# Will this change to a Trainium2 kernel pass its check?

The kernel runs 4 model parts in a row (lintf, samvit, mingru, tinystar) on the 8 cores of one Trainium2 chip. It is written with Tile and Bass and kept as a source tree under src/, which a build step joins into one file. The check builds it, runs it in the instruction-level simulator with the race detector on, and compares the outputs with a reference. The source before the change passes.

## The change

~~~diff
--- a/src/common/stream.py
+++ b/src/common/stream.py
@@ -1,7 +1,7 @@
 from src.common.isa import F32
 from src.common.lanes import Mark
 RING = 32
-IN_FLIGHT = 1_100_000
+IN_FLIGHT = 4_000_000
 LARGE = 60_000
 class Batch:
     def __init__(self, name, loads, queue="sync"):
--- a/src/lintf/loads.py
+++ b/src/lintf/loads.py
@@ -17,7 +17,7 @@
     up, down = tiled(i("w_mup")), i("w_mdown").rearrange("(k p) n -> p k n", p=128)
     ups = [Batch(f"l.up{k}", [(t("l.up")[:, k, :], up[:, k, :])]) for k in range(4)]
     vec = wide_loads([i(n) for n in C.WIDE_M], t("l.wide_m")) + tall_loads([i("b_mup")], t("l.tall"))
-    out += [ups[0], Batch("l.vec", vec), Batch("l.rows2", rows[3:]), *ups[1:]]
+    out += [Batch("l.vec", vec), Batch("l.rows2", rows[3:]), *ups]
     out += [Batch(f"l.down{c}", pieces(t("l.down"), down, 8 * c, 8 * c + 8, 4)) for c in range(2)]
     return out
 
--- a/src/lintf/mix.py
+++ b/src/lintf/mix.py
@@ -46,11 +46,10 @@
     b = p.act.after(high).copy(t("l.mT")[:, 2:4, :], src(3))
     p.bank[2].free, p.bank[3].free = a, b
     return [a, b]
-def stage(p, k, states, idle):
+def stage(p, k, states):
     q = queries(p, k)
     residual(p)
-    idle(p)
-    spin(p, 4, 3)
+    spin(p, 4, 5)
     state = summed(p, states)
     mT = ratio(p, q, state)
     return chain(p, p.bank[RESIDUAL].ap, rows_by(p.t("l.mT"), p.t("l.wo"), ALL), [mT, p.stream.mark("l.wo")], part="next")
--- a/src/schedule.py
+++ b/src/schedule.py
@@ -29,14 +29,12 @@
     first, second = s_loads.batches(p, core)
     m_own, m_late = m_loads.batches(p)
     vec, kn, vn, t_first, t_late = t_loads.batches(p, core)
-    p.stream.add_first(first[:2] + m_own[:1] + [vec])
-    for batches in (first[2:], second, m_own[1:], [kn], m_late, t_first, [vn], t_late):
+    for batches in (first, second, m_own[:1], [vec], m_own[1:], [kn], m_late, t_first, [vn], t_late):
         p.stream.add(batches)
 def ahead(p):
-    s_attend.ahead(p)
     m_scan.ahead(p)
     t_query.ahead(p)
-    p.dve.after(p.stream.mark("t.vec")).tensor_scalar(p.t("t.eighth"), p.t("t.rows")[0:2, :], 0.125, None, ALU.mult)
+    p.dve.tensor_scalar(p.t("t.eighth"), p.t("t.rows")[0:2, :], 0.125, None, ALU.mult)
 def run(tc, ins, outs):
     with ExitStack() as stack, tc.manual_schedule():
         p = Program(tc, ins, outs, PLAN, stack)
@@ -45,20 +43,20 @@
         side = nc.vector.snap(nc.vector.partition_id() // 4)
         p.gathered = slots.gathered(p)
         with p.section("lintf"):
-            p.stream.through("l.up0")
+            p.stream.through("l.rows2")
             core = nc.sync.partition_id()
             fill(p, core)
-            p.stream.through("t.vec")
             consts.make(p)
             nc.gpsimd.remote_dma_hostgen_rebase()
             k, mine = l_attend.stage(p)
             states = exchange.gather(p, "states", t("l.states"), t("l.mine").rearrange("p j f -> p (j f)"), mine)
-            p.stream.through("l.down1", after=states.here)
-            y = l_mlp.stage(p, l_mix.stage(p, k, states, ahead))
+            p.stream.through("s.rows", after=states.here)
+            y = l_mlp.stage(p, l_mix.stage(p, k, states))
             warm.spin(p, 0, 10)
             rows = exchange.swap(p, "rows", t("l.pair")[:, 0, :], t("l.pair")[:, 1, :], y)
             p.stream.through("s.far", after=rows.here)
         with p.section("samvit"):
+            s_attend.ahead(p)
             s_attend.prepare(p)
             qk, v = s_attend.stage(p, side)
             m_windows.prepare(p)
@@ -71,6 +69,7 @@
             p.stream.through("m.gate", after=halves.here)
         with p.section("mingru"):
             p.act.engine.preload_act_table(FN.Silu)
+            ahead(p)
             piece, y1 = m_windows.stage(p, None)
             pieces = exchange.gather(p, "pieces", t("m.pieces"), t("m.piece").rearrange("p k r -> p (k r)"), piece)
             p.stream.through("m.up", after=pieces.here)
~~~

## Review

The change alters src/common/stream.py, src/lintf/loads.py, src/lintf/mix.py and src/schedule.py. What is the order of stream.add, stream.through and the ahead calls in src/schedule.py before the change?

~~~text
$ cat -n src/schedule.py | sed -n '1,80p'
1	from contextlib import ExitStack
2	from src.common import consts, exchange, outputs, slots, warm
3	from src.common.isa import ALU, FN
4	from src.common.program import Program
5	from src.lintf import attend as l_attend
6	from src.lintf import loads as l_loads
7	from src.lintf import mix as l_mix
8	from src.lintf import mlp as l_mlp
9	from src.lintf import plan as l_plan
10	from src.mingru import loads as m_loads
11	from src.mingru import mlp as m_mlp
12	from src.mingru import plan as m_plan
13	from src.mingru import scan as m_scan
14	from src.mingru import windows as m_windows
15	from src.samvit import attend as s_attend
16	from src.samvit import loads as s_loads
17	from src.samvit import mlp as s_mlp
18	from src.samvit import plan as s_plan
19	from src.samvit import scores as s_scores
20	from src.tinystar import attend as t_attend
21	from src.tinystar import keys as t_keys
22	from src.tinystar import loads as t_loads
23	from src.tinystar import mlp as t_mlp
24	from src.tinystar import plan as t_plan
25	from src.tinystar import query as t_query
26	from src.tinystar import total as t_total
27	PLAN = [*consts.PLAN, *slots.PLAN, *l_plan.PLAN, *s_plan.PLAN, *m_plan.PLAN, *t_plan.PLAN]
28	def fill(p, core):
29	    first, second = s_loads.batches(p, core)
30	    m_own, m_late = m_loads.batches(p)
31	    vec, kn, vn, t_first, t_late = t_loads.batches(p, core)
32	    p.stream.add_first(first[:2] + m_own[:1] + [vec])
33	    for batches in (first[2:], second, m_own[1:], [kn], m_late, t_first, [vn], t_late):
34	        p.stream.add(batches)
35	def ahead(p):
36	    s_attend.ahead(p)
37	    m_scan.ahead(p)
38	    t_query.ahead(p)
39	    p.dve.after(p.stream.mark("t.vec")).tensor_scalar(p.t("t.eighth"), p.t("t.rows")[0:2, :], 0.125, None, ALU.mult)
40	def run(tc, ins, outs):
41	    with ExitStack() as stack, tc.manual_schedule():
42	        p = Program(tc, ins, outs, PLAN, stack)
43	        t, nc = p.t, p.nc
44	        p.stream.add(l_loads.batches(p))
45	        side = nc.vector.snap(nc.vector.partition_id() // 4)
46	        p.gathered = slots.gathered(p)
47	        with p.section("lintf"):
48	            p.stream.through("l.up0")
49	            core = nc.sync.partition_id()
50	            fill(p, core)
51	            p.stream.through("t.vec")
52	            consts.make(p)
53	            nc.gpsimd.remote_dma_hostgen_rebase()
54	            k, mine = l_attend.stage(p)
55	            states = exchange.gather(p, "states", t("l.states"), t("l.mine").rearrange("p j f -> p (j f)"), mine)
56	            p.stream.through("l.down1", after=states.here)
57	            y = l_mlp.stage(p, l_mix.stage(p, k, states, ahead))
58	            warm.spin(p, 0, 10)
59	            rows = exchange.swap(p, "rows", t("l.pair")[:, 0, :], t("l.pair")[:, 1, :], y)
60	            p.stream.through("s.far", after=rows.here)
61	        with p.section("samvit"):
62	            s_attend.prepare(p)
63	            qk, v = s_attend.stage(p, side)
64	            m_windows.prepare(p)
65	            mT = s_scores.stage(p, qk, v)
66	            heads = exchange.swap(p, "heads", t("s.other"), t("s.mT").rearrange("p j r -> p (j r)"), mT)
67	            p.stream.through("s.down1", after=heads.here)
68	            s_mlp.early(p, mT)
69	            part = s_mlp.stage(p, heads)
70	            halves = exchange.scatter(p, "halves", t("s.halves"), t("s.part"), part, "R (m S j) c -> S (R m j) c", m=4, j=4)
71	            p.stream.through("m.gate", after=halves.here)
72	        with p.section("mingru"):
73	            p.act.engine.preload_act_table(FN.Silu)
74	            piece, y1 = m_windows.stage(p, None)
75	            pieces = exchange.gather(p, "pieces", t("m.pieces"), t("m.piece").rearrange("p k r -> p (k r)"), piece)
76	            p.stream.through("m.up", after=pieces.here)
77	            t_keys.turn(p, range(0, 12), (4, 5, 6, 7), t_keys.double(p))
78	            warm.spin(p, 1, 7)
79	            g = m_scan.stage(p, pieces)
80	            trail = exchange.scatter(p, "trail", t("m.gT"), t("m.g"), g)
~~~

Before the change, lines 32 and 39 use add_first and a wait on t.vec, and ahead runs inside lintf; the changed line for t.eighth has no explicit wait. What do add_first, through, mark and IN_FLIGHT do in src/common/stream.py?

~~~text
$ cat -n src/common/stream.py | sed -n '1,80p'
1	from src.common.isa import F32
2	from src.common.lanes import Mark
3	RING = 32
4	IN_FLIGHT = 1_100_000
5	LARGE = 60_000
6	class Batch:
7	    def __init__(self, name, loads, queue="sync"):
8	        self.name, self.loads, self.queue = name, loads, queue
9	class Stream:
10	    def __init__(self, program):
11	        self.nc = program.nc
12	        self.ring = [program.tc.alloc_semaphore(f"load{i}") for i in range(RING)]
13	        self.order, self.issued = [], 0
14	        self.begin()
15	    def begin(self):
16	        self.count, self.live, self.done, self.flying = [0] * RING, {}, [], []
17	    def add(self, batches):
18	        self.order += batches
19	    def add_first(self, batches):
20	        self.order[:0] = batches
21	    def through(self, name, after=None):
22	        self.hold(after)
23	        while True:
24	            batch = self.order.pop(0)
25	            self.issue(batch)
26	            if batch.name == name:
27	                return
28	    def hold(self, mark):
29	        if mark is not None:
30	            self.nc.sync.wait_ge(mark.sem, mark.count)
31	    def issue(self, batch):
32	        large = size_of(batch.loads[0][0]) >= LARGE
33	        groups = [[load] for load in batch.loads] if large else [batch.loads]
34	        self.live[batch.name] = [self.load(group, getattr(self.nc, batch.queue)) for group in groups]
35	    def load(self, loads, engine):
36	        slot = self.issued % RING
37	        self.issued += 1
38	        if self.count[slot]:
39	            engine.wait_ge(self.ring[slot], self.count[slot])
40	        self.count[slot] += 16 * len(loads)
41	        mark = Mark(self.ring[slot], self.count[slot])
42	        if engine is self.nc.sync:
43	            self.make_room(sum(size_of(dst) for dst, _ in loads), mark)
44	        for dst, src in loads:
45	            engine.dma_start(out=dst, in_=src).then_inc(self.ring[slot], 16)
46	        self.done += [(mark, dst) for dst, _ in loads]
47	        return mark
48	    def make_room(self, size, mark):
49	        while self.flying and sum(n for n, _ in self.flying) + size > IN_FLIGHT:
50	            _, oldest = self.flying.pop(0)
51	            self.nc.sync.wait_ge(oldest.sem, oldest.count)
52	        self.flying.append((size, mark))
53	    def mark(self, *names):
54	        return [self.live.get(n) for n in names]
55	    def finish(self, done):
56	        for mark, ap in self.done:
57	            t = ap.tensor
58	            done.setdefault((mark.sem, mark.count), []).append(t[tuple(slice(None) for _ in t.shape)])
59	def size_of(ap):
60	    n = 4 if ap.dtype == F32 else 2
61	    for k in ap.shape:
62	        n *= k
63	    return n
~~~

Lines 3, 12 and 35 to 52 show a ring of 32 semaphores with 16 per load, a slot wait on reuse, and make_room adding sync waits above IN_FLIGHT. begin at line 15 resets counts and live marks. Where does the program call begin and finish?

~~~text
$ cat -n src/common/program.py | sed -n '1,80p'
1	from contextlib import contextmanager
2	from src.common.arena import Arena
3	from src.common.lanes import EPOCH, Lane
4	from src.common.stream import Stream
5	class Bank:
6	    def __init__(self, ap):
7	        self.ap, self.free = ap, None
8	class Program:
9	    def __init__(self, tc, ins, outs, plan, stack):
10	        self.tc, self.nc = tc, tc.nc
11	        nc = tc.nc
12	        self.ins = {k: v[tuple(slice(None) for _ in v.shape)] for k, v in ins.items()}
13	        self.outs = [v[:, :] for v in outs]
14	        engines = dict(pe=nc.tensor, act=nc.scalar, dve=nc.vector, pool=nc.gpsimd)
15	        self.lanes = {k: Lane(k, e, tc.alloc_semaphore("lane_" + k)) for k, e in engines.items()}
16	        self.pe, self.act, self.dve, self.pool = (self.lanes[k] for k in engines)
17	        self.arena = Arena(tc, plan, stack)
18	        self.pairs = self.arena.pairs
19	        self.bank = [Bank(self.pairs[i // 2][:, i % 2, :]) for i in range(8)]
20	        self.stream = Stream(self)
21	        self.entered = False
22	    def t(self, name):
23	        return self.arena.ap(name)
24	    @contextmanager
25	    def section(self, name):
26	        done = {}
27	        EPOCH[0] += 1
28	        with self.tc.tile_critical(name=name, done=done):
29	            for lane in self.lanes.values():
30	                lane.begin()
31	            for bank in self.bank:
32	                bank.free = None
33	            self.stream.begin()
34	            self.finished, self.foreign = {}, []
35	            yield
36	            self.stream.finish(done)
37	            for sem, count, ap in self.foreign:
38	                done.setdefault((sem, count), []).append(whole(ap))
39	            for lane in self.lanes.values():
40	                assert lane.covered, f"{name}: the last instructions of {lane.name} raise nothing"
41	                if lane.count:
42	                    late = [whole(a) for n, a in lane.touched.items() if n not in self.finished]
43	                    done.setdefault((lane.sem, lane.count), []).extend(late)
44	            for tensor, mark in self.finished.values():
45	                done.setdefault((mark.sem, mark.count), []).append(tensor)
46	    def finish(self, ap, mark):
47	        self.finished[ap.tensor.name] = (whole(ap), mark)
48	def whole(ap):
49	    t = ap.tensor
50	    return t[tuple(slice(None) for _ in t.shape)]
~~~

Lines 24 to 45 of program.py show that each section is one tile_critical whose done map carries the stream marks and lane counts, so marks vanish between sections. Which waits does a Lane add through after, and does it skip None marks, in lanes.py?

~~~text
$ cat -n src/common/lanes.py | sed -n '1,80p'
1	EPOCH = [0]
2	class Mark:
3	    def __init__(self, sem, count):
4	        self.sem, self.count, self.epoch = sem, count, EPOCH[0]
5	class Quiet:
6	    def __init__(self, lane):
7	        self.lane = lane
8	    def __getattr__(self, op):
9	        return lambda *args, **how: self.lane.issue(op, False, args, how)
10	class Lane:
11	    def __init__(self, name, engine, sem):
12	        self.name, self.engine, self.sem = name, engine, sem
13	        self.quiet = Quiet(self)
14	        self.begin()
15	    def begin(self):
16	        self.count, self.covered, self.seen, self.touched = 0, True, {}, {}
17	    def after(self, *marks):
18	        for m in marks:
19	            if isinstance(m, (list, tuple)):
20	                self.after(*m)
21	            elif m is not None and m.epoch == EPOCH[0] and self.seen.get(id(m.sem), 0) < m.count:
22	                self.engine.wait_ge(m.sem, m.count)
23	                self.seen[id(m.sem)] = m.count
24	        return self
25	    def issue(self, op, marked, args, how):
26	        for a in (*args, *how.values()):
27	            tensor = getattr(a, "tensor", None)
28	            if tensor is not None and tensor.name not in self.touched:
29	                self.touched[tensor.name] = a
30	        inst = getattr(self.engine, op)(*args, **how)
31	        self.covered = marked
32	        if not marked:
33	            return None
34	        inst.then_inc(self.sem, 1)
35	        self.count += 1
36	        return Mark(self.sem, self.count)
37	    def __getattr__(self, op):
38	        return lambda *args, **how: self.issue(op, True, args, how)
~~~

Lanes lines 17 to 24 skip None and other-epoch marks. The stream names named in schedule.py are issued from the batch lists. Which batches, destinations and queues does src/mingru/loads.py list in the own and late groups?

~~~text
$ cat -n src/mingru/loads.py | sed -n '1,60p'
1	from src.common.stream import Batch
2	from src.common.vectors import pieces, tall_loads, tiled
3	from src.mingru import config as C
4	def batches(p):
5	    i, t = (lambda n: p.ins["mingru_" + n]), p.t
6	    plain = lambda name, src: Batch("m." + name, pieces(t("m." + name), i(src).rearrange("(k p) n -> p k n", p=128), 0, i(src).shape[0] // 128, 4))
7	    split = lambda name, src: Batch("m." + name, pieces(t("m." + name), tiled(i(src)), 0, 4, 1))
8	    w = lambda name, src: Batch("m." + name, [(t("m." + name), tiled(i(src)))])
9	    row = lambda n: i(n).rearrange("(a n) -> a n", a=1)
10	    small = Batch("m.vec", tall_loads([i("b_u"), i("b_f")], t("m.vec")) + [
11	        (t("m.rows"), row("b_o")),
12	        (t("m.ga"), row("g_a").to_broadcast([C.OWN, C.WIDTH])),
13	        (t("m.gm"), row("g_m").to_broadcast([C.ROWS, C.WIDTH])),
14	    ])
15	    own = [small, w("wf", "w_f"), w("wu", "w_u"), w("wy", "w_y"), plain("wo", "w_o")]
16	    return own, [split("gate", "w_mgate"), split("up", "w_mup"), plain("down", "w_mdown")]
~~~

mingru/loads.py lines 15 and 16 put m.vec first in own and m.gate first in late, so the new order issues t.vec ahead of m.gate. The hazards are t.eighth losing its wait and the ahead steps sharing banks. Which m tiles does m_windows.prepare read, and with which waits?

~~~text
$ cat -n src/mingru/windows.py | sed -n '1,80p'
1	from src.common.isa import ALU, FN
2	from src.common.mm import chain
3	from src.common.turn import bf16, turn
4	from src.common.vectors import FOUR
5	from src.mingru import config as C
6	N = C.OWN
7	def prepare(p):
8	    t, ident = p.t, p.t("ident")
9	    p.pool.tensor_tensor(t("m.fold"), ident[:, 0:64], ident[:, 64:128], ALU.add)
10	    p.pool.tensor_copy(t("m.order")[:, 0 : C.CRIT], ident[:N, C.REST : C.ROWS])
11	    p.pool.tensor_copy(t("m.order")[:, C.CRIT : C.ROWS], ident[:N, 0 : C.REST])
12	def stage(p, halves):
13	    t, fold, src = p.t, p.t("m.fold"), p.t("s.halves")
14	    low, twin, high = p.bank[0], p.bank[1], p.bank[2]
15	    a = chain(p, low.ap[:N, :], [(fold, src[:, 0:512])], halves)
16	    b = chain(p, twin.ap[:N, :], [(fold, src[:, 0:512])])
17	    c = chain(p, high.ap[:N, 0:256], [(fold, src[:, 512:768])])
18	    y = p.dve.after(a).tensor_copy(t("m.y1")[:, 0:512], low.ap[:N, :])
19	    total, root = t("m.total")[:, 0:1], t("m.total")[:, 1:2]
20	    s = p.act.after(b).activation(t("m.junk"), twin.ap[:N, :], FN.Square, accum_out=total)
21	    s = p.dve.after(s).tensor_scalar(root, total, 1.0 / C.WIDTH, C.EPS, ALU.mult, ALU.add)
22	    s = p.pool.after(s).tensor_tensor(root, root, t("half")[:N, :], ALU.pow)
23	    xn = p.dve.after(y, s).scalar_tensor_tensor(t("m.xn"), t("m.y1")[:, 0:512], root, t("m.ga"), ALU.mult, ALU.mult)
24	    c = p.act.after(c).copy(t("m.y1")[:, 512:768], high.ap[:N, 0:256])
25	    (m,) = turn(p, t("m.xn"), (3,), (FOUR,), xn)
26	    turned = bf16(p.bank[3])[:, 0 : 4 * N].rearrange("p (k r) -> p k r", k=4)
27	    piece = p.dve.after(m).tensor_copy(t("m.piece"), turned[:, :, 0 : C.SENT])
28	    low.free, twin.free, high.free, p.bank[3].free = y, s, c, piece
29	    return piece, c
~~~

m_windows.prepare at lines 7 to 11 reads ident, so m.vec is not read there. Lines 14 to 17 of windows.py write banks 0, 1 and 2 with one mark, halves, and do not show a bank.free wait in this file. Now ahead runs in front of that: which banks and tiles does m_scan.ahead touch in src/mingru/scan.py?

~~~text
$ cat -n src/mingru/scan.py | sed -n '1,80p'
1	from src.common.isa import ALU, FN
2	from src.common.mm import chain
3	from src.common.vectors import columns
4	from src.mingru import config as C
5	def ahead(p):
6	    t = p.t
7	    m = columns(p, t("m.cols")[:, 0:2], [(t("m.vec"), [slice(0, 128)])], 2, p.stream.mark("m.vec"), p.act)
8	    p.pool.after(m).tensor_scalar(t("m.cols")[:, 2:3], t("m.cols")[:, 1:2], C.SHIFT, 0.5, ALU.add, ALU.mult)
9	def stage(p, pieces):
10	    t, cols = p.t, p.t("m.cols")
11	    f, u, y = (p.bank[b].ap[:, 0 : C.LENGTH] for b in (4, 5, 6))
12	    x = t("m.pieces").rearrange("p r (k m j) -> p k m r j", k=4, j=4)
13	    over = lambda w: [(w[:, k, :], x[:, k, 0:10, :, :]) for k in range(4)]
14	    mf, mu, my = chain(p, f, over(t("m.wf")), [pieces.there, p.stream.mark("m.wf", "m.wu", "m.wy"), [p.bank[b].free for b in (4, 5, 6)]]), chain(p, u, over(t("m.wu"))), chain(p, y, over(t("m.wy")))
15	    th, keep, feed, trail, side = (t("m." + n) for n in ("th", "keep", "feed", "trail", "side"))
16	    a = p.act.after(mf).activation(th, f, FN.Tanh, bias=cols[:, 2:3], scale=0.5)
17	    k = p.dve.after(a).tensor_scalar(keep, th, 0.5, 0.5, ALU.mult, ALU.add)
18	    b = p.pool.after(a).tensor_scalar(feed, th, -0.5, 0.5, ALU.mult, ALU.add)
19	    d = p.dve.after(mu, b).scalar_tensor_tensor(feed, u, cols[:, 0:1], feed, ALU.add, ALU.mult)
20	    s = p.act.after(my).activation(side, y, FN.Silu)
21	    d = p.dve.after(k, d).tensor_tensor_scan(trail, keep, feed, 0.0, ALU.mult, ALU.add)
22	    split = lambda x, first, n: x[:, first : first + 8 * n].rearrange("p (m s j) -> p s m j", s=8, j=4)
23	    for c, (dst, first, n) in enumerate(((slice(0, C.CRIT), 8 * C.REST, C.CRIT), (slice(C.CRIT, C.ROWS), 0, C.REST))):
24	        out = t("m.g")[:, :, dst].rearrange("p s (m j) -> p s m j", j=4)
25	        m = p.dve.after(d, s).tensor_tensor(out, split(trail, first, n), split(side, first, n), ALU.mult)
26	    return m
~~~

Lines 5 to 8 of scan.py write m.cols with columns on the act lane and then on the pool lane, and line 16 reads column 2 behind mf alone. What waits does columns, in src/common/vectors.py, place before it writes its bank, and what does it leave in bank.free?

~~~text
$ cat -n src/common/vectors.py | sed -n '1,50p'
1	from src.common.isa import BF16
2	def every(step, k, start=0):
3	    return slice(start + k, start + 128 * step, step)
4	FOUR = [every(4, k) for k in range(4)]
5	SIX = [every(6, k) for k in range(6)]
6	JOINED = FOUR + [every(2, k, 512) for k in range(2)]
7	REPEATED = FOUR + [every(2, k) for k in range(2)]
8	def tiled(src, joined=False):
9	    if joined:
10	        return [src[0:512, :].rearrange("(p k) n -> p k n", k=4), src[512:768, :].rearrange("(p k) n -> p k n", k=2)]
11	    return src.rearrange("(p k) n -> p k n", p=128)
12	def pieces(tile, src, first, last, step):
13	    return [(tile[:, k : k + step, :], src[:, k : k + step, :]) for k in range(first, last, step)]
14	def wide_loads(vectors, stack):
15	    return [(stack[i : i + 1, : v.shape[0]], v.rearrange("(a n) -> a n", a=1)) for i, v in enumerate(vectors)]
16	def tall_loads(vectors, stack):
17	    loads, at = [], 0
18	    for v in vectors:
19	        n = v.shape[0] // 128
20	        loads.append((stack[at : at + n, :], v.rearrange("(a n) -> a n", n=128)))
21	        at += n
22	    assert at == stack.shape[0]
23	    return loads
24	def columns(p, cols, parts, bank, ready, lane):
25	    dst = p.bank[bank].ap.bitcast(BF16)
26	    at, todo = 0, [(stack, s) for stack, slices in parts for s in slices]
27	    for i, (stack, s) in enumerate(todo):
28	        rows = stack.shape[0]
29	        step = rows + rows % 2
30	        lane_ = p.pe.after(ready, p.ident_ready, p.bank[bank].free)
31	        m = (lane_ if i == len(todo) - 1 else lane_.quiet).transpose(dst[:, at : at + rows], stack[:, s], p.t("ident")[:rows, :rows])
32	        at += step
33	    src = dst[:, 0:at]
34	    out = lane.after(m).copy(cols[:, 0:at], src) if lane is p.act else lane.after(m).tensor_copy(cols[:, 0:at], src)
35	    p.bank[bank].free = out
36	    return out
~~~

columns writes its bank on the tensor lane behind ready, ident_ready and bank.free, and leaves the act copy as bank[2].free for m.cols; windows.py line 17 then rewrites bank 2 in the same section with no mark. Which banks and waits does t_query.ahead in src/tinystar/query.py add between the two?

~~~text
$ cat -n src/tinystar/query.py | sed -n '1,70p'
1	from src.common.isa import ALU, FN
2	from src.common.mm import bias_col, bias_row, chain, cols_by, rows_by
3	from src.common.norm import centred, statistics
4	from src.common.turn import bf16
5	from src.common.vectors import JOINED, REPEATED, SIX, columns
6	from src.tinystar import config as C
7	B = C.SEQS
8	def ahead(p):
9	    t, pool = p.t, p.pool
10	    parts = [(t("t.wide"), JOINED), (t("t.wide"), SIX), (t("t.tall"), [slice(0, 128)])]
11	    columns(p, t("t.cols"), parts, 3, p.stream.mark("t.vec"), p.act)
12	    pool.tensor_copy(t("t.swap")[:, 0:64], t("ident")[:, 64:128])
13	    pool.tensor_copy(t("t.swap")[:, 64:128], t("ident")[:, 0:64])
14	    pool.after(p.stream.mark("t.vec")).tensor_copy(t("t.sel"), t("t.pick"))
15	def prepare(p):
16	    pool, t = p.pool, p.t
17	    p.act.engine.preload_act_table(FN.Exp)
18	    p.zeros = [pool.memset(t("t.qq"), 0.0), pool.memset(t("t.pr")[:, :, 1, 320:384], 0.0)]
19	def affine(p, out, src, tiles, gain, bias, mark):
20	    four = p.t("t.cols")[:, tiles : tiles + 24].rearrange("p (k v) -> p k v", v=4)
21	    column = lambda v: four[:, :, v : v + 1].to_broadcast([128, 6, B])
22	    m = p.dve.after(mark).tensor_tensor(p.t("t.hf"), src, column(gain), ALU.mult)
23	    return p.dve.after(m).tensor_tensor(out, p.t("t.hf"), column(bias), ALU.add)
24	def turned(p, xn, tiles, bank, mark):
25	    dst = bf16(p.bank[bank])[:, 0 : 6 * B]
26	    for n, s in enumerate(tiles):
27	        lane = p.pe.after(mark, p.bank[bank].free)
28	        m = (lane if n == 5 else lane.quiet).transpose(dst[:, n * B : n * B + B], xn[:, s], p.t("ident")[:B, :B])
29	    return m, dst.rearrange("p (k r) -> p k r", k=6)
30	def stage(p):
31	    t, cols = p.t, p.t("t.cols")
32	    x = t("m.y2")[:B, :]
33	    root = statistics(p, x, C.CHUNKS, t("stat"), t("mean"), t("root")[:, 0:1], C.EPS, None)
34	    xn = centred(p, t("t.xn")[:, 0:512], x, t("mean"), t("root")[:, 0:1], root)
35	    m, src = turned(p, t("t.xn")[:, 0:512], REPEATED, 0, xn)
36	    hT = affine(p, t("t.hT"), src, C.TILES_A, C.GAIN_A, C.BIAS_A, m)
37	    p.bank[0].free = hT
38	    p.doubled = p.dve.tensor_copy(t("t.wk")[:, :, 1, :], t("t.wk")[:, :, 0, :])
39	    p.stream.through("t.down", after=hT)
40	    q, qb = None, p.bank[1]
41	    for j in range(6):
42	        q = chain(p, qb.ap[:, j * B : j * B + B], cols_by(t("t.hT"), t("t.wq"), slice(j * 128, j * 128 + 128)), hT)
43	    out = qb.ap[:, 0 : 6 * B].rearrange("p (k r) -> p k r", k=6)
44	    bias = cols[:, C.BIAS_Q : C.BIAS_Q + 6].rearrange("p (k a) -> p k a", a=1).to_broadcast([128, 6, B])
45	    q = p.dve.after(q).tensor_tensor(t("t.hf"), out, bias, ALU.add)
46	    q = p.dve.after(q).tensor_scalar(t("t.qT"), t("t.hf"), C.SCALE, None, ALU.mult)
47	    s = chain(p, p.bank[0].ap[:, 0 : 6 * B], [(t("t.swap"), t("t.qT").rearrange("p k r -> p (k r)"))], [q, p.bank[0].free])
48	    swapped = p.bank[0].ap[:, 0 : 6 * B].rearrange("p (k r) -> p k r", k=6)
49	    marks = []
50	    for lo, even, odd in ((0, t("t.qT"), swapped), (64, swapped, t("t.qT"))):
51	        for first, src in ((0, even), (6, odd)):
52	            dst, part = t("t.qq")[lo : lo + 64, :, first : first + 6], src[lo : lo + 64, :, :].rearrange("p k r -> p r k")
53	            marks.append(p.act.after(s, p.zeros).copy(dst, part) if src is swapped else p.dve.after(s, p.zeros).tensor_copy(dst, part))
54	    p.bank[0].free = marks
55	    return marks, new_key(p, hT), new_rows(p, hT)
56	def new_key(p, hT):
57	    t, kb = p.t, p.bank[2]
58	    wk = t("t.wk").rearrange("p k a e -> p k (a e)")
59	    k = chain(p, kb.ap[:, 0:B], cols_by(t("t.hT"), wk, slice(0, 128)) + [bias_col(p, t("t.rows"), C.ROW_K, slice(0, 128), B)], [hT, p.doubled])
60	    kb.free = p.act.after(k).copy(t("t.kT")[64:128, :, 2, 64], kb.ap[64:128, 0:B])
61	    return kb.free
62	def new_rows(p, hT):
63	    t, vb = p.t, p.bank[3]
64	    steps = rows_by(t("t.hT"), t("t.wv"), slice(0, 64)) + [bias_row(p, t("t.rows"), C.ROW_V, slice(0, 64), B)]
65	    v = chain(p, vb.ap[:B, 0:64], steps, [hT, vb.free])
66	    vb.free = p.act.after(v).copy(t("t.vnew"), vb.ap[:B, 0:64])
67	    return vb.free
68	def new_values(p, v):
69	    t, marks = p.t, []
70	    for bank, seqs in ((0, range(0, 8)), (1, range(8, B))):
~~~

t_query.ahead writes bank 3 through columns with an act copy to t.cols, and adds no PE wait on the bank 2 copy to m.cols. The open point is now the rewrite of bank 2 by windows.py line 17 and of bank 3 by turn at line 25. Does chain in src/common/mm.py wait on a bank's free mark by itself?

~~~text
$ cat -n src/common/mm.py | sed -n '1,60p'
1	def chain(p, out, steps, ready=None, part=None):
2	    for i, (a, b, *marks) in enumerate(steps):
3	        last = i == len(steps) - 1
4	        lane = p.pe.after(ready, marks)
5	        m = (lane if last else lane.quiet).matmul(out, a, b, start=part != "next" and i == 0, stop=last, skip_group_check=part is not None)
6	    return m
7	def rows_by(xT, w, cols):
8	    return [(xT[:, k, :], w[:, k, cols]) for k in range(xT.shape[1])]
9	def cols_by(xT, w, cols):
10	    return [(w[:, k, cols], xT[:, k, :]) for k in range(xT.shape[1])]
11	def bias_row(p, stack, i, cols, rows):
12	    n = i + 1
13	    return (p.t("ident")[:n, i : i + 1].to_broadcast([n, rows]), stack[:n, cols])
14	def bias_col(p, stack, i, cols, rows):
15	    n = i + 1
16	    return (stack[:n, cols], p.t("ident")[:n, i : i + 1].to_broadcast([n, rows]))
~~~

chain in mm.py lines 1 to 6 waits on ready and step marks and not on bank.free, so windows.py line 17 gives bank 2 no wait on the m.cols copy. Next open side: s_attend.ahead now runs in samvit right in front of prepare and stage. Which banks, tiles and waits do those three take in src/samvit/attend.py?

~~~text
$ cat -n src/samvit/attend.py | sed -n '1,75p'
1	from concourse import bass
2	from src.common.isa import ALU, FN
3	from src.common.mm import bias_row, chain, cols_by, rows_by
4	from src.common.norm import centred, statistics
5	from src.common.turn import bf16, scaled, turn
6	from src.common.vectors import JOINED, REPEATED, SIX, columns
7	from src.common.warm import spin
8	from src.samvit import config as C
9	EVEN, ODD = 5, 6
10	Q_BANKS, K_BANKS = (2, 3, 7), (0, 1, 2)
11	def ahead(p):
12	    parts = [(p.t("s.wide"), JOINED), (p.t("s.wide"), SIX), (p.t("s.tall"), [slice(0, 128)])]
13	    columns(p, p.t("s.cols"), parts, 1, p.stream.mark("s.vec"), p.act)
14	def prepare(p):
15	    t = p.t
16	    p.act.engine.preload_act_table(FN.Exp)
17	    p.dve.tensor_scalar(t("s.half")[:2, :], t("s.rows")[:2, :], 0.5, None, ALU.mult)
18	    for par, b in enumerate((EVEN, ODD)):
19	        chain(p, p.bank[b].ap[:, 0:384], [(t("flip"), t("s.hank")[:, par::2, :])], part="first")
20	def norm(p, side):
21	    t, cols = p.t, p.t("s.cols")
22	    x = t("s.x").rearrange("p a f -> p (a f)")
23	    m = p.dve.tensor_copy(t("s.x"), t("l.pair")[:, bass.ds(side, 1), :])
24	    spin(p, 4, 2, m)
25	    root = statistics(p, x, C.CHUNKS, t("stat"), t("mean"), t("root")[:, 0:1], C.EPS, m)
26	    xn = centred(p, t("s.xn")[:, 0:512], x, t("mean"), t("root")[:, 0:1], root)
27	    turned = turn(p, t("s.xn")[:, 0:512], (1, 0), (REPEATED[4:6], REPEATED[0:4]), xn)[::-1]
28	    marks = []
29	    for lane, bank, tiles in ((p.dve, 0, range(0, 4)), (p.act, 1, range(4, 6))):
30	        for n, i in enumerate(tiles):
31	            m = scaled(p, lane, t("s.hT")[:, i, :], bf16(p.bank[bank])[:, n * 128 : n * 128 + 128],
32	                       C.column(cols, C.TILES_A, i, C.GAIN_A), C.column(cols, C.TILES_A, i, C.BIAS_A), turned[bank])
33	        p.bank[bank].free = m
34	        marks.append(m)
35	    return marks
36	def project(p, hT):
37	    t, cols = p.t, p.t("s.cols")
38	    vb = p.bank[4]
39	    for j in range(3):
40	        s = slice(j * 128, j * 128 + 128)
41	        qb, kb = p.bank[Q_BANKS[j]], p.bank[K_BANKS[j]]
42	        q = chain(p, qb.ap[:, 0:128], cols_by(t("s.hT"), t("s.wq"), s), [hT, qb.free])
43	        q = p.dve.after(q).tensor_scalar(t("s.qT")[:, j, :], qb.ap[:, 0:128], cols[:, C.BIAS_Q + j : C.BIAS_Q + j + 1], C.SCALE, ALU.add, ALU.mult)
44	        k = chain(p, kb.ap[:, 0:128], cols_by(t("s.hT"), t("s.wk"), s), kb.free)
45	        k = p.act.after(k).activation(t("s.kT")[:, j, :], kb.ap[:, 0:128], FN.Identity, bias=cols[:, C.BIAS_K + j : C.BIAS_K + j + 1])
46	        qb.free, kb.free = q, k
47	    v = chain(p, vb.ap[:, 0:384], rows_by(t("s.hT"), t("s.wv"), slice(0, 384)) + [bias_row(p, t("s.rows"), C.ROW_V, slice(0, 384), 128)])
48	    v = p.dve.after(v).tensor_copy(t("s.v"), vb.ap[:, 0:384].rearrange("p (h f) -> p h f", h=6))
49	    vb.free = v
50	    p.stream.through("s.up2", after=hT[0])
51	    return [q, k], v
52	def stage(p, side):
53	    return project(p, norm(p, side))
~~~

attend.py line 13 leaves bank 1 and s.cols with the act copy, line 27 turns into banks 1 and 0, and lines 29 to 32 read s.cols on dve and act behind turned marks. Does turn in src/common/turn.py wait on bank.free, for bank 1 here and bank 3 in windows.py?

~~~text
$ cat -n src/common/turn.py | sed -n '1,50p'
1	from src.common.isa import ALU, BF16, FN
2	def bf16(bank, rows=128):
3	    return bank.ap.bitcast(BF16)[:rows, :]
4	def turn(p, src, banks, tiles, ready):
5	    rows, marks = src.shape[0], []
6	    ident = p.t("ident")[:rows, :rows]
7	    for b, ks in zip(banks, tiles):
8	        dst = bf16(p.bank[b])
9	        for n, s in enumerate(ks):
10	            last = n == len(ks) - 1
11	            lane = p.pe.after(ready, p.bank[b].free)
12	            m = (lane if last else lane.quiet).transpose(dst[:, n * rows : (n + 1) * rows], src[:, s], ident)
13	        marks.append(m)
14	    return marks
15	def scaled(p, lane, out, src, gain, bias, mark):
16	    if lane is p.dve:
17	        if bias is None:
18	            return lane.after(mark).tensor_scalar(out, src, gain, None, ALU.mult)
19	        return lane.after(mark).tensor_scalar(out, src, gain, bias, ALU.mult, ALU.add)
20	    return lane.after(mark).activation(out, src, FN.Identity, bias=0.0 if bias is None else bias, scale=gain)
~~~

turn.py line 11 waits on bank.free, which covers bank 1 in samvit and bank 3 in mingru; bank 2 in windows.py line 17 goes through chain and is not covered. A question for the check is whether the changed kernel stops on bank 2 in mingru.

## Verdict

1. The change delays s.vec, s.rows, m.vec and t.vec, raises IN_FLIGHT, and moves m_scan.ahead and t_query.ahead into mingru, directly before m_windows.stage.
2. Loads: m.vec and t.vec precede m.gate, so samvit issues them; the done map of that section carries the stream marks (program.py 24 to 45) for the t.rows and m.ga readers in mingru. Ring reuse keeps its wait (stream.py 38, 39).
3. samvit: ahead leaves bank 1 to the act copy, and turn waits on bank.free (turn.py 11), which also orders s.cols. Bank 3 in mingru is closed by the same line.
4. The pool write of m.cols column 2 (scan.py 8) stands before windows.py 22 on the pool lane; dve waits for the mark of 22 at 23, and the tensor lane waits for the mark of 23 in turn.
5. Bank 2 stays open: columns transposes m.vec into it and the act lane copies it to m.cols (vectors.py 34). windows.py 17 then writes bank 2 with chain, without a mark; chain ignores bank.free (mm.py 1 to 6), and halves is None.
6. Before, the copy ran in lintf, a section of its own. Now the act read and the tensor write of bank 2 have no order, and the Silu table load likely delays the copy. The result is likely a data race.

Forecast: data race.

## The check

~~~text
tile_stack_lintf_samvit_mingru_tinystar.py: 46 modules, 1577 lines
E   concourse.bass_interp.WorkerRaceCondition: Worker process crashed during simulation: 1 (exit code 1), 2 (exit code 1), 3 (exit code 1), 4 (exit code 1), 5 (exit code 1), 6 (exit code 1), 7 (exit code 1)
E   Worker 1 raised bass_rust.PsumBankConflict: PSUM bank conflict (core 0): PE WRITE(pair1) and the earlier Activation READ(pair1) both use PSUM bank 2, partitions 0-31, and nothing orders them: the earlier instruction is Activation instruction #68 and engine PE is only synchronized with Activation instructions through #67. Two engines may not access one 2048-byte PSUM bank within the same 32-partition quadrant at the same time, reads included and whether or not their bytes overlap (here partitions 0-127 on Activation and 0-63 on PE): the bank is one single-ported RAM per partition and the hardware does not arbitrate. On trn2 the NEFF runs to completion and NRT reports TRAINIUM_NC_ERROR_TYPE_PSUM_COLLISION (NRT_EXEC_COMPLETED_WITH_ERR, code 1004), a colliding read can return corrupted data and a colliding Activation or DVE write is mostly dropped; measured for every pairing of a PE write, an Activation read or write and a DVE read or write in one block, clean across quadrants and across banks. Order the two with a semaphore wait, or put them on different banks. (neuron-cc's schedule
E   Prior Instruction I-1916 : ACT TensorCopy wait:S[lane_pe]>=64 out=[dt.float32@timed_kernel/m.cols_1913_set:[[3, 128], [1, 2]]] in=[dt.bfloat16@pair1_set:[[2048, 128], [1, 2]]]  update:S[lane_act]++1 layer=timed_kernel
E   Current Instruction I-1944 :  PE Matmult out=[dt.float32@pair1_set:[[1024, 64], [1, 256]]] in=[dt.bfloat16@timed_kernel/s.halves_1860_set+512:[[768, 128], [1, 256]], dt.bfloat16@timed_kernel/m.fold_1135_set:[[64, 128], [1, 64]]] start_tensor_calc=True stop_tensor_calc=True tile_size=(128, 64) tile_position=(0, 0)  update:S[lane_pe]++1 layer=timed_kernel
E   Prior READ AP: PhysicalAccessPattern(ap=[[2048, 128], [1, 2]], offset=0, dtype=dt.bfloat16, dynamic_ap_info=None, memref='pair1', memsetref='pair1_set', shape_register=None, bass_ap=None)
E   Current WRITE AP: PhysicalAccessPattern(ap=[[1024, 64], [1, 256]], offset=0, dtype=dt.float32, dynamic_ap_info=None, memref='pair1', memsetref='pair1_set', shape_register=None, bass_ap=None)
E   Prior Instruction Traceback:
E     File "test_sim_stack_lintf_samvit_mingru_tinystar.py", line 1161, in test_tile_stack_lintf_samvit_mingru_tinystar
E       _rtest()
E     File "test_sim_stack_lintf_samvit_mingru_tinystar.py", line 867, in test_tile_stack_lintf_samvit_mingru_tinystar
E       _ret = tile_stack_lintf_samvit_mingru_tinystar_kernel(tc, ins, outs)
E     File "src/main.py:16, in tile_stack_lintf_samvit_mingru_tinystar_kernel
E       schedule__run(tc, ins, outs)
E     File "src/schedule.py:72, in schedule__run
E       schedule__ahead(p)
E     File "src/schedule.py:35, in schedule__ahead
E       mingru_scan__ahead(p)
E     File "src/mingru/scan.py:7, in mingru_scan__ahead
E       m = common_vectors__columns(p, t("m.cols")[:, 0:2], [(t("m.vec"), [slice(0, 128)])], 2, p.stream.mark("m.vec"), p.act)
E     File "src/common/vectors.py:34, in common_vectors__columns
E       out = lane.after(m).copy(cols[:, 0:at], src) if lane is p.act else lane.after(m).tensor_copy(cols[:, 0:at], src)
E     File "src/common/lanes.py:38, in <lambda>
E       return lambda *args, **how: self.issue(op, True, args, how)
E     File "src/common/lanes.py:30, in issue
E       inst = getattr(self.engine, op)(*args, **how)
E   Current Instruction Traceback:
E     File "test_sim_stack_lintf_samvit_mingru_tinystar.py", line 1161, in test_tile_stack_lintf_samvit_mingru_tinystar
E       _rtest()
E     File "test_sim_stack_lintf_samvit_mingru_tinystar.py", line 867, in test_tile_stack_lintf_samvit_mingru_tinystar
E       _ret = tile_stack_lintf_samvit_mingru_tinystar_kernel(tc, ins, outs)
E     File "src/main.py:16, in tile_stack_lintf_samvit_mingru_tinystar_kernel
E       schedule__run(tc, ins, outs)
E     File "src/schedule.py:73, in schedule__run
E       piece, y1 = mingru_windows__stage(p, None)
E     File "src/mingru/windows.py:17, in mingru_windows__stage
E       c = common_mm__chain(p, high.ap[:mingru_windows__N, 0:256], [(fold, src[:, 512:768])])
E     File "src/common/mm.py:5, in common_mm__chain
E       m = (lane if last else lane.quiet).matmul(out, a, b, start=part != "next" and i == 0, stop=last, skip_group_check=part is not None)
E     File "src/common/lanes.py:38, in <lambda>
E       return lambda *args, **how: self.issue(op, True, args, how)
E     File "src/common/lanes.py:30, in issue
E       inst = getattr(self.engine, op)(*args, **how)
E   (The other workers' errors are in this exception's `raised`, and on stderr.)
1 failed
~~~

## Finding the cause

The check answered that it stops in mingru on PSUM bank 2: the Activation read from vectors.py line 34 and the PE write from windows.py line 17 have no order. This patch makes the third chain take the bank's free mark. Does the kernel pass with that one wait?

The message names a PSUM bank conflict on bank 2: the PE matmul of windows.py line 17 against the earlier Activation copy into m.cols from vectors.py line 34, with PE synchronized to Activation through #67 while the copy is #68. In the change, schedule.py calls ahead in mingru directly before m_windows.stage. scan.py line 7 transposes m.vec into bank 2, and the act copy is kept as bank[2].free. The PE then reaches chain for bank 2, which gets no mark and does not look at bank.free (mm.py lines 1 to 6), so it may write while the copy still reads. Before the change, ahead ran in the lintf section.

~~~diff
--- a/src/mingru/windows.py
+++ b/src/mingru/windows.py
@@ -14,7 +14,7 @@
     low, twin, high = p.bank[0], p.bank[1], p.bank[2]
     a = chain(p, low.ap[:N, :], [(fold, src[:, 0:512])], halves)
     b = chain(p, twin.ap[:N, :], [(fold, src[:, 0:512])])
-    c = chain(p, high.ap[:N, 0:256], [(fold, src[:, 512:768])])
+    c = chain(p, high.ap[:N, 0:256], [(fold, src[:, 512:768])], high.free)
     y = p.dve.after(a).tensor_copy(t("m.y1")[:, 0:512], low.ap[:N, :])
     total, root = t("m.total")[:, 0:1], t("m.total")[:, 1:2]
     s = p.act.after(b).activation(t("m.junk"), twin.ap[:N, :], FN.Square, accum_out=total)
~~~

The kernel likely passes: the third chain waits for the act copy of m.cols, whose own wait is for a transpose that stands earlier on the PE, so no cycle arises. Banks 0 and 1 are untouched by ahead in mingru, and turn already waits on bank 3.

~~~text
tile_stack_lintf_samvit_mingru_tinystar.py: 46 modules, 1577 lines
Relative error of output 0 in the simulator: 2.730e-03
Relative error of output 1 in the simulator: 4.127e-03
Relative error of output 2 in the simulator: 5.179e-03
Relative error of output 3 in the simulator: 6.184e-03
1 passed
~~~

## Why

The change calls ahead in the mingru section, directly before m_windows.stage. There columns (src/common/vectors.py, lines 34 and 35) has the act lane copy bank 2 into m.cols and keeps that copy's mark as bank[2].free. Line 17 of src/mingru/windows.py then writes bank 2 through chain, which received no mark and does not consult bank.free. The first run stopped with PsumBankConflict: the PE write and Activation instruction #68 both use bank 2, while PE is synchronized with Activation only through #67. Passing high.free to that one chain, with the rest of the change kept, made the check pass. In these runs, the unmarked chain on bank 2 held while the m.cols copy lay in the earlier lintf section, failed with the copy ahead of it in mingru, and held there once it took the bank's free mark.

Read before the verdict: src/schedule.py:1-80, src/common/stream.py:1-80, src/common/program.py:1-80, src/common/lanes.py:1-80, src/mingru/loads.py:1-60, src/mingru/windows.py:1-80, src/mingru/scan.py:1-80, src/common/vectors.py:1-50, src/tinystar/query.py:1-70, src/common/mm.py:1-60, src/samvit/attend.py:1-75, src/common/turn.py:1-50.
